# Will this change to a Trainium2 kernel pass its check?

The kernel runs 3 model parts in a row (ditxl, bertb, codegen350) on the 8 cores of one Trainium2 chip. It is written with Tile and Bass and kept as a source tree under src/, which a build step joins into one file. The check builds it, runs it in the instruction-level simulator with the race detector on, and compares the outputs with a reference. The source before the change passes.

## The change

~~~diff
--- a/src/common/exchange.py
+++ b/src/common/exchange.py
@@ -11,6 +11,14 @@
     def sem(self):
         return self.free.pop(0)
     def broadcast(self, out, in_, **form):
+        self.n = getattr(self, "n", -1) + 1
+        if self.n in (0, 3, 4, 5):
+            sems = [self.sem() for _ in range(CORES)]
+            for arm in self.p.tc.SwitchCoreId(POOL, n=128):
+                inc = self.cc.remote_dma_broadcast_einops(out, in_, remote_sem=sems[arm.logical % CORES], **form)
+            for s in sems:
+                self.cc.wait_inc(s, inc // CORES, acquire=[out], block_collective=True)
+            return
         recv = self.sem()
         inc = self.cc.remote_dma_broadcast_einops(out, in_, remote_sem=recv, **form)
         self.cc.wait_inc(recv, inc, acquire=[out])
--- a/src/schedule.py
+++ b/src/schedule.py
@@ -22,7 +22,7 @@
     return ditxl_config.shards(every) | bertb_config.shards(every) | codegen350_config.shards(every)
 WRITTEN = ("d.mod_rows_a", "d.mod_rows_b", "d.mod_rows_c", "d.mix_own", "d.h2_mate", "d.got",
            "b.x", "b.mix_own", "b.h_mate", "b.got", "c.h_every", "c.parts")
-EXCHANGES = len(WRITTEN) + 3
+EXCHANGES = len(WRITTEN) + 3 + 28
 HOLDS = {"d.oproj": "d.mix_own", "b.qkv": "b.x", "b.oproj": "b.mix_own", "b.up": "b.h_mate", "b.out": "b.got", "c.qkv": "c.h_every"}
 def stages(d, b, c):
     keys = lambda first, last: lambda: c.turn_keys(first, last)
~~~

## Review

The diff changes Exchange.broadcast in src/common/exchange.py so that calls 0, 3, 4 and 5 take eight semaphores each instead of one. This read, from the hunk's own file, asks how the free list of semaphores is built, where CORES comes from, and what the unchanged methods do with the semaphores they take.

~~~text
$ cat -n src/common/exchange.py | sed -n '1,60p'
1	from concourse import mybir
2	from concourse.replica_groups import get_hbm_peer
3	from src.common.prog import CORES
4	GROUPS = [list(range(CORES))]
5	POOL = [mybir.EngineType.Pool]
6	class Exchange:
7	    def __init__(self, p, stack, outs, sems):
8	        self.p = p
9	        self.cc = stack.enter_context(p.tc.collective(replica_groups=GROUPS, shared_outs=outs, sems=sems))
10	        self.free = list(self.cc.sems)
11	    def sem(self):
12	        return self.free.pop(0)
13	    def broadcast(self, out, in_, **form):
14	        recv = self.sem()
15	        inc = self.cc.remote_dma_broadcast_einops(out, in_, remote_sem=recv, **form)
16	        self.cc.wait_inc(recv, inc, acquire=[out])
17	    def swap(self, out, in_):
18	        recv, engines = self.sem(), set()
19	        for arm in self.p.tc.SwitchCoreId(POOL, n=128):
20	            mate = get_hbm_peer(arm.pa)
21	            engines.add(mate.peer_dma_mask.bit_count())
22	            self.cc.remote_dma(out, in_, remote_sem=recv, pid=mate.peer_pid, routing_id=mate.peer_routing_id, dma_engine_mask=mate.peer_dma_mask)
23	        (count,) = engines
24	        self.cc.wait_inc(recv, count, acquire=[out])
~~~

The free list comes from cc.sems, one popped per broadcast or swap at lines 12-24, and CORES from src/common/prog.py. The change gives each sender its own semaphore, so hazards are the pool size, the per-sender count inc // CORES, and whether the form splits evenly. Following the names broadcast and EXCHANGES: which callers exist, and with which forms?

~~~text
$ grep -rnE 'broadcast\(|\.swap\(|EXCHANGES|Exchange\(|CORES\b|SwitchCoreId' src
src/ditxl/attn.py:70:            return nc.vector.tensor_tensor(dst, view(b)[:, :, :HD], rec.to_broadcast([OWN, 4, HD]), ALU.mult)
src/ditxl/attn.py:106:    p.exchange.broadcast(p.arena("d.mix_own")[:], p.arena("d.mix")[:], rearrange="R p S c -> S p R c")
src/ditxl/mod.py:1:from src.common.prog import ACT, ALU, AXES, CORES
src/ditxl/mod.py:3:ROWS = D // CORES
src/ditxl/mod.py:22:    cores = p.ident32[: CORES * K, : CORES * K].rearrange("q (r n) -> q n r", n=K)
src/ditxl/mod.py:40:    p.exchange.broadcast(rows[:], row[:], repeat="R (g n) c -> S (R n) g c", sizes={"n": K})
src/ditxl/residual.py:15:        nc.vector.tensor_tensor(x1t[:, k0 : k0 + n, :], out, gated[:, k0 : k0 + n].unsqueeze(2).to_broadcast([128, n, OWN]), ALU.add)
src/ditxl/residual.py:21:    p.exchange.swap(got[:], part[:])
src/ditxl/oproj.py:45:    p.exchange.swap(s.h2_mate[:], s.h2[:])
src/schedule.py:25:EXCHANGES = len(WRITTEN) + 3
src/schedule.py:49:        p.exchange = Exchange(p, stack, written, EXCHANGES)
src/common/mm.py:7:    out, ones = p.arena.bank(bank), p.ones[:].unsqueeze(1).to_broadcast([128, 4, 128])
src/common/prog.py:8:CORES = 8
src/common/stream.py:28:    return vec[:].unsqueeze(0).to_broadcast([rows, vec.shape[0]])
src/common/exchange.py:3:from src.common.prog import CORES
src/common/exchange.py:4:GROUPS = [list(range(CORES))]
src/common/exchange.py:13:    def broadcast(self, out, in_, **form):
src/common/exchange.py:19:        for arm in self.p.tc.SwitchCoreId(POOL, n=128):
src/common/tnorm.py:8:        return col.unsqueeze(2).to_broadcast(list(self.c.shape))
src/common/tnorm.py:18:        mean = sums.unsqueeze(1).to_broadcast(list(self.c.shape))
src/common/tnorm.py:27:        nc.vector.tensor_tensor(self.c, self.c, self.var.unsqueeze(1).to_broadcast(list(self.c.shape)), ALU.mult)
src/common/gather.py:4:from src.common.prog import BF, CORES
src/common/gather.py:7:    first = arm.logical - arm.logical % CORES
src/common/gather.py:12:        self.slots = p.nc.dram_tensor(name, [CORES, rows, out.shape[1]], BF)[:, :, :]
src/common/gather.py:17:        for arm in self.p.tc.SwitchCoreId(POOL, n=512):
src/common/gather.py:18:            rank, root = arm.logical % CORES, root_of(arm)
src/common/gather.py:22:                cc.wait_inc(recv, CORES * ENGINES.bit_count(), acquire=[self.slots])
src/common/gather.py:29:                dst = self.out[first : first + CORES * count, :].rearrange("(s i) c -> s i c", i=count)
src/bertb/attn.py:33:        nc.vector.tensor_tensor(out_mix[:, half * 4 : half * 4 + 4, h * HD : (h + 1) * HD], out[:, :, :HD], rec.to_broadcast([OWN, 4, HD]), ALU.mult)
src/bertb/attn.py:43:    p.exchange.broadcast(p.arena("b.mix_own")[:], p.arena("b.mix")[:], rearrange="R p S c -> S p R c")
src/bertb/qkv.py:11:    p.exchange.broadcast(s.x[:], p.y0[:], repeat="R p k t -> S p R k t")
src/bertb/out.py:5:    bias = p.arena("b.two_bias")[:].unsqueeze(2).to_broadcast([128, K, OWN])
src/bertb/out.py:10:    p.exchange.swap(got[:], part[:])
src/bertb/oproj.py:5:    bias = s.cols.all("b_o", K).unsqueeze(2).to_broadcast([128, K, OWN])
src/bertb/oproj.py:29:    p.exchange.swap(s.h_mate[:], h[:])
src/codegen350/norm_in.py:10:        nc.vector.tensor_tensor(x[:, first : first + count, :], before.c[:, :count, :OWN], bias[:, :count].to_broadcast([128, count, OWN]), ALU.add)
src/codegen350/norm_in.py:15:    p.exchange.broadcast(every[:], own[:], repeat="R p k t -> S p R k t")
src/codegen350/loads.py:26:    angles = [whole(n, i[n][:, :].to_broadcast([128, TURN])) for n in ("cos", "sin")]
src/codegen350/qkv.py:8:    cos, sin = (p.arena("c." + n)[:].unsqueeze(1).unsqueeze(1).to_broadcast([128, K, 2 * MINE, TURN]) for n in ("cos", "sin"))
src/codegen350/out.py:10:    p.exchange.broadcast(parts[:], p.arena("c.part")[:], rearrange="R (S i) f -> S (R i) f")
~~~

The callers are ditxl/mod.py:40, ditxl/attn.py:106, bertb/qkv.py:11, bertb/attn.py:43, codegen350/norm_in.py:15 and codegen350/out.py:10, with differing forms. The hazards are pool exhaustion, a sender's count differing from inc // CORES, an arm using a wrong semaphore, block_collective stalling, and a lost acquire. From EXCHANGES at src/schedule.py:25: in which order do stages run, and what is the semaphore pool?

~~~text
$ cat -n src/schedule.py | sed -n '1,80p'
1	from contextlib import ExitStack
2	from src.bertb import config as bertb_config
3	from src.bertb import layer as bertb
4	from src.bertb import plan as bertb_plan
5	from src.codegen350 import config as codegen350_config
6	from src.codegen350 import layer as codegen350
7	from src.codegen350 import plan as codegen350_plan
8	from src.common import consts
9	from src.common.arena import Arena
10	from src.common.exchange import Exchange
11	from src.common.lanes import Lanes
12	from src.common.order import by_hand
13	from src.common.prog import PSUM, Prog
14	from src.common.stream import Stream
15	from src.ditxl import config as ditxl_config
16	from src.ditxl import layer as ditxl
17	from src.ditxl import plan as ditxl_plan
18	PHASES = ("d.in", "d.qkv", "d.attn", "d.oproj", "d.up", "d.down", "d.out",
19	          "b.qkv", "b.attn", "b.oproj", "b.up", "b.down", "b.out",
20	          "c.in", "c.qkv", "c.attn", "c.out")
21	def shard_spec(every):
22	    return ditxl_config.shards(every) | bertb_config.shards(every) | codegen350_config.shards(every)
23	WRITTEN = ("d.mod_rows_a", "d.mod_rows_b", "d.mod_rows_c", "d.mix_own", "d.h2_mate", "d.got",
24	           "b.x", "b.mix_own", "b.h_mate", "b.got", "c.h_every", "c.parts")
25	EXCHANGES = len(WRITTEN) + 3
26	HOLDS = {"d.oproj": "d.mix_own", "b.qkv": "b.x", "b.oproj": "b.mix_own", "b.up": "b.h_mate", "b.out": "b.got", "c.qkv": "c.h_every"}
27	def stages(d, b, c):
28	    keys = lambda first, last: lambda: c.turn_keys(first, last)
29	    return {
30	        "d.in": [d.first_norm], "d.qkv": [d.qkv], "d.attn": [d.attention, b.columns, c.columns], "d.oproj": [d.project],
31	        "d.up": [d.up, b.turn_columns, c.turn_columns], "d.down": [d.down], "d.out": [b.hand_over, d.rows, keys(0, 16)],
32	        "b.qkv": [b.qkv, lambda: d.send_rows(d.p.arena("b.x"))], "b.attn": [b.attention, keys(16, 48)], "b.oproj": [lambda: d.store(1, 2), b.project, keys(48, 64)],
33	        "b.up": [lambda: d.store(0), b.up, c.turn_weights], "b.down": [b.down, c.clear], "b.out": [b.second_norm],
34	        "c.in": [c.first_norm, keys(64, 96), b.rows, c.residual],
35	        "c.qkv": [c.qkv, lambda: b.send_rows(b.p.arena("c.h_every"))], "c.attn": [c.attention, b.store], "c.out": [c.finish],
36	    }
37	def run(tc, ins, outs):
38	    p = Prog(tc, ins, outs)
39	    p.arena = Arena(p, PHASES, {"const": consts.PLAN, "d": ditxl_plan.SBUF, "b": bertb_plan.SBUF, "c": codegen350_plan.SBUF})
40	    with tc.sbuf_pool(name="arena", bufs=1) as sbuf, tc.tile_pool(name="banks", bufs=1, space=PSUM) as psum, ExitStack() as stack:
41	        p.arena.open(sbuf, psum)
42	        p.stream = Stream(p, p.nc.sync, 6, "load")
43	        p.side = Stream(p, p.nc.scalar, 10, "side")
44	        p.lanes = Lanes(p, "lane", act=p.nc.scalar, dve=p.nc.vector)
45	        p.made = tc.alloc_semaphore("made")
46	        d, b, c = ditxl.Layer(p), bertb.Layer(p), codegen350.Layer(p)
47	        p.arena.enter(PHASES[0])
48	        written = [p.arena(n)[:] for n in WRITTEN] + [d.s.out.slots, b.s.out.slots, c.open_rows()]
49	        p.exchange = Exchange(p, stack, written, EXCHANGES)
50	        stack.enter_context(by_hand(p))
51	        d.first_loads()
52	        consts.make(p)
53	        order = stages(d, b, c)
54	        for phase in PHASES:
55	            p.arena.enter(phase)
56	            if phase in HOLDS:
57	                p.stream.after(p.arena(HOLDS[phase]))
58	            p.stream.pump(phase)
59	            for stage in order[phase]:
60	                stage()
~~~

The changed lines of src/common/exchange.py call remote_dma_broadcast_einops, wait_inc with block_collective and SwitchCoreId, whose rules are set in the library. This look, from those names in the diff, asks where in lib/concourse they are defined and which file holds the meaning of block_collective and of the returned increment.

~~~text
$ grep -rnE 'def remote_dma_broadcast_einops|block_collective|def wait_inc|SwitchCoreId|def remote_dma|class .*Collective' lib/concourse
(library or docs, not printed)
~~~

src/schedule.py:23-26 and 49 show the pool is len(WRITTEN) + 3 = 12 + 3 = 15, raised by 28. The search pointed to lib/concourse/tile.py:603-727 for the collective's rules. What do those lines demand of sends, semaphores and waits?

~~~text
$ cat -n lib/concourse/tile.py | sed -n '640,719p'
(library or docs, not printed)
~~~

The next lines, from def wait_inc at line 727 on: what does acquire order, and how does block_collective place the wait on Pool?

~~~text
$ cat -n lib/concourse/tile.py | sed -n '720,799p'
(library or docs, not printed)
~~~

The same search pointed to lib/concourse/bass.py:811 for remote_dma_broadcast_einops. This look asks what increment the method returns, whether that increment counts all senders on one semaphore, and whether anything in it forbids a remote semaphore that differs from core to core.

~~~text
$ cat -n lib/concourse/bass.py | sed -n '800,879p'
(library or docs, not printed)
~~~

lib/concourse/bass.py:811-846 passes the call on to a Rust method and does not show the increment; lib/concourse/tile.py:640-782 showed that a wait with block_collective=True executes on Pool, that whatever the same collective sends, signals or waits for afterwards is kept behind it on the Pool queue by the issue-order token, and that wait_inc in arms may name different slots. The pool limit, the value of inc and broadcasts inside arms stay open. Where does lib/concourse/tile.py define the collective's broadcast and checks on slots?

~~~text
$ grep -rnE 'def _?(remote_dma|collective|_transfer|SwitchCoreId|_raise|_note|_announced|_sends|_check)|remote_dma_broadcast_einops|_sems_raising|semaphores? (left|available|exhaust)|too many' lib/concourse/tile.py
(library or docs, not printed)
~~~

The search pointed to lib/concourse/tile.py:952 for the collective's broadcast and to 2027, 2110 and 2266 for slot limits. What does the broadcast return as inc, and does it, inside an arm, still count all senders of the group?

~~~text
$ cat -n lib/concourse/tile.py | sed -n '945,1024p'
(library or docs, not printed)
~~~

lib/concourse/tile.py:1009 shows that inc is the trigger instruction's remote_sem_inc(), but those lines do not say over which senders it sums, so inc // CORES stays open. From that name: where in the library or simulator is remote_sem_inc defined, and how much does one sender add to each receiver, itself included?

~~~text
$ grep -rnE 'def remote_sem_inc|remote_sem_inc\(|broadcast_(remote|local)_sem_inc|[Bb]roadcast.{0,60}(increment|adds|raises).{0,60}(each|every|per) |self.?(send|copy|write)s? .{0,20}sem' lib/concourse
(library or docs, not printed)
~~~

Besides calls, the search gave the definitions as stubs, lib/concourse/mybir.pyi:1175 and 1192, so the sum behind remote_sem_inc is not yet shown. This look, from the same call in the diff, turns to the pages in docs: what increment does a broadcast deliver per sender and receiver?

~~~text
$ grep -rnE '[Bb]roadcast.*(sem|inc|engine|queue|sender)|remote_sem|SwitchCoreId|(sem|inc|wait).*per sender|block_collective|collective.*semaphores' docs
(library or docs, not printed)
~~~

That search of docs did not give the broadcast's count per sender, so inc // CORES stays open. The pool of 15 + 28 = 43 also stays open; the search in lib/concourse/tile.py pointed to collective_fits at 2027 and collective_slots_wanted at 2110. Following sems at src/common/exchange.py:9, how many semaphores may one collective take there?

~~~text
$ cat -n lib/concourse/tile.py | sed -n '2027,2106p'
(library or docs, not printed)
~~~

lib/concourse/tile.py:2027-2053 showed that collective_fits allows at most NUM_COLLECTIVE_SEM_LANES for sems, and asks besides that the barrier semaphores fit, but those lines give no value, so the limit against 43 stays open, as does the sum behind inc. Does the changed kernel pass the check?

## Verdict

1. The change: four broadcasts send inside a SwitchCoreId on Pool, each core on sems[arm.logical % CORES], and then execute eight Pool waits. Before, src/common/exchange.py:14-16 used one semaphore and a marker that executes nothing.
2. Pool of semaphores: src/schedule.py:23-25 gives 12 + 3 = 15. Each changed call takes 8 instead of 1, so 4 * 7 = 28 more, and 43 are asked for. lib/concourse/tile.py:2042 limits this by NUM_COLLECTIVE_SEM_LANES, whose value was not read. This stays open; 43 likely fits.
3. Count: lib/concourse/tile.py:1009 returns remote_sem_inc(), which line 16 waited for as the whole arrival. Its sum over senders was not read. If eight senders add equal shares, own share included, inc // CORES is exact for each semaphore. This stays open; the shares are likely equal.
4. Arms: lib/concourse/tile.py:756-759 lets wait_inc in arms announce different slots, which speaks of the waits rather than the sends, and swap at src/common/exchange.py:19 already sends from the same form of switch.
5. Data: every one of the eight waits acquires out, so later readers follow all arrivals.
6. Deadlock: lib/concourse/tile.py:747-749 and 771-773 hold this collective's later sends behind a blocking wait. Each core makes its one send of the set before its waits, so no send of the set is held by them. A hand-made order of other Pool work, src/schedule.py:50, was not read; this stays open, and a cycle is unlikely.
7. The count weighs most; it likely comes out exact. Result: passes.

Forecast: passes.

## The check

~~~text
tile_stack_ditxl_bertb_codegen350.py: 45 modules, 1673 lines
Relative error of output 0 in the simulator: 2.317e-03
Relative error of output 1 in the simulator: 4.220e-03
Relative error of output 2 in the simulator: 5.569e-03
1 passed
~~~

## What the pass rests on

The changed kernel passed, which closes the open limit of 43 and agrees with inc // CORES as a count. The point that most separates it from the old form is one semaphore per sender, since each wait asks for one sender's share. What does lib/concourse say that a SemaphoreRace is?

~~~text
$ grep -rnE 'SemaphoreRace|semaphore race|Semaphore race' lib/concourse
(library or docs, not printed)
~~~

That search gave the class at lib/concourse/race_detector.pyi:42, derived from RaceCondition, and no text on when it is raised, so that stays open. This patch lets all eight senders raise one semaphore while the eight waits stay. Do the waits at partial totals then still pass?

In the changed Exchange.broadcast each sender has its own semaphore, so a wait for inc // CORES is met by exactly that sender's arrivals. With one semaphore taken once and listed eight times, all senders raise it, and the eight Pool waits ask for running totals of one to eight shares. Any sender's arrivals can then meet the first seven waits. The last wait still asks for the full total, so the data should be ordered, but the race detector should likely report a SemaphoreRace at a partial wait.

~~~diff
--- a/src/common/exchange.py
+++ b/src/common/exchange.py
@@ -13,7 +13,7 @@
     def broadcast(self, out, in_, **form):
         self.n = getattr(self, "n", -1) + 1
         if self.n in (0, 3, 4, 5):
-            sems = [self.sem() for _ in range(CORES)]
+            sems = [self.sem()] * CORES
             for arm in self.p.tc.SwitchCoreId(POOL, n=128):
                 inc = self.cc.remote_dma_broadcast_einops(out, in_, remote_sem=sems[arm.logical % CORES], **form)
             for s in sems:
~~~

The build should pass; the run on 8 cores should likely stop with a SemaphoreRace on the shared semaphore of the first broadcast, because a Pool wait for a partial total can be met by increments of different senders.

~~~text
tile_stack_ditxl_bertb_codegen350.py: 45 modules, 1673 lines
E   concourse.bass_interp.WorkerRaceCondition: Worker process crashed during simulation: 1 (exit code 1), 4 (exit code 1), 7 (exit code 1)
E   Worker 1 raised bass_rust.SemaphoreRace: Pool (I-487) waits for semaphore $122 collective_0_88 >= 2, which can be met by core 0 (I-359) (incremented it to 2) and also by core 6 (I-355) (incremented it to 6): on hardware the wait may pass after either.
E   (The other workers' errors are in this exception's `raised`, and on stderr.)
1 failed
~~~

## Why

In src/common/exchange.py the changed calls give each sender its own semaphore through sems[arm.logical % CORES], and each Pool wait asks for inc // CORES on one of them, so no other sender's arrivals can meet it. The run with all eight senders on one semaphore and the eight waits kept bears this out: worker 1 raised SemaphoreRace because Pool's wait for collective_0_88 >= 2 could be met by core 0 and also by core 6. The runs do not isolate acquire=[out] or block_collective, since neither was altered alone. In these runs, a Pool wait for a partial total on a semaphore raised by several senders failed, while announcements of the whole total on such a semaphore, and Pool waits for one sender's share on its own semaphore, held.

Read before the verdict: src/common/exchange.py:1-60, src/schedule.py:1-80, lib/concourse/tile.py:640-719, lib/concourse/tile.py:720-799, lib/concourse/bass.py:800-879, lib/concourse/tile.py:945-1024, lib/concourse/tile.py:2027-2106.
